# Will this change to a Trainium2 kernel pass its check?

The kernel runs 3 model parts in a row (fnetl, yuan, dsdec) on the 8 cores of one Trainium2 chip. It is written with Tile and Bass and kept as a source tree under src/, which a build step joins into one file. The check builds it, runs it in the instruction-level simulator with the race detector on, and compares the outputs with a reference. The source before the change passes.

## The change

~~~diff
--- a/src/fnetl/fold.py
+++ b/src/fnetl/fold.py
@@ -1,38 +1,31 @@
 import concourse.bass as bass
 from src.common import norms, tables
-from src.common.kinds import ALU, F32, P
+from src.common.kinds import ACT, ALU, F32, P
 from src.common.layout import cols
 from src.common.matmul import chain
-from src.fnetl.config import COLS, D, EPS, HALF, KT, NC, NT
+from src.fnetl.config import COLS, D, EPS, HALF, KT, NT
 def weights(ctx):
-    nc, w, upg, minus, consts = ctx.nc, ctx["f_up"], ctx["f_upg"], ctx["f_minus"], ctx.consts
+    nc, w, upg, consts = ctx.nc, ctx["f_up"], ctx["f_upg"], ctx.consts
     for k in range(KT):
         nc.vector.tensor_scalar(upg[:, k, :], w[:, k // 2, k % 2, :], consts.column("fnetl_g_a0", k), None, ALU.mult)
     nc.vector.tensor_copy(ctx["f_beta"][:].rearrange("p (c m) -> p c m", m=2), consts.tiles("fnetl_b_a0", KT))
-    sums = ctx.bank("colsum", [P, NC], F32)
-    chain(ctx, sums[:], [(consts.ones, upg[:, k, :]) for k in range(KT)])
-    nc.gpsimd.memset(minus[:], 0.0)
-    for row in (0, 32, 64):
-        nc.vector.tensor_scalar(minus[row : row + 1, :], sums[row : row + 1, :], -1.0, None, ALU.mult)
-    rest = minus[64:65, :]
-    nc.vector.scalar_tensor_tensor(rest, sums[64:65, :], -1.0, rest, ALU.mult, ALU.subtract)
-    bias = ctx.bank("bias", [P, NT], F32)
+    ps = ctx.bank("fold", [P, 2, NT], F32)
     for n in range(NT):
-        chain(ctx, bias[:, n : n + 1], [(cols(w[:, k // 2, k % 2, :], n), ctx["f_beta"][:, k : k + 1]) for k in range(KT)])
+        chain(ctx, ps[:, 0, n : n + 1], [(cols(w[:, k // 2, k % 2, :], n), ctx["f_beta"][:, k : k + 1]) for k in range(KT)])
+        chain(ctx, ps[:, 1, n : n + 1], [(cols(upg[:, k, :], n), consts.ones[:, :1]) for k in range(KT)])
     out = ctx["f_bias"][:].rearrange("p (c m) -> p c m", m=2)
-    nc.vector.tensor_tensor(out, bias[:].rearrange("p (c m) -> p c m", m=2), consts.tiles("fnetl_b_m0up", NT), ALU.add)
+    nc.vector.tensor_tensor(out, ps[:, 0].rearrange("p (c m) -> p c m", m=2), consts.tiles("fnetl_b_m0up", NT), ALU.add)
+    nc.vector.tensor_copy(ctx["f_colsum"][:], ps[:, 1])
 def stats(ctx):
-    nc, got, mean, rstd, tmp, mean3 = ctx.nc, ctx["f_sumsg"], ctx["f_mean"], ctx["f_rstd"], ctx["f_tmp"], ctx["f_mean3"]
+    nc, got, rstd, shift, tmp = ctx.nc, ctx["f_sumsg"], ctx["f_rstd"], ctx["f_shift"], ctx["f_tmp"]
     for par in (1, 0):
         first, second = (ctx.bank(n, [P, COLS], F32, "side") for n in ("s1", "s2"))
         for i, ps in enumerate((first, second)):
             nc.tensor.matmul(ps[:], lhsT=ctx["f_eight"][:], rhs=got[:, par, i, :], start=True, stop=True)
-        nc.vector.tensor_scalar(mean[:, par], first[:], 1.0 / D, None, ALU.mult)
-        nc.vector.tensor_tensor(tmp[:, par], mean[:, par], mean[:, par], ALU.mult)
+        nc.scalar.activation(tmp[:, par], first[:], ACT.Square, scale=1.0 / D)
         nc.vector.scalar_tensor_tensor(tmp[:, par], second[:], 1.0 / D, tmp[:, par], ALU.mult, ALU.subtract)
         norms.rsqrt(ctx, rstd[:, par], tmp[:, par], EPS)
-        nc.vector.tensor_copy(mean3[:, par, :], mean[:96, par])
-        nc.vector.tensor_tensor(mean3[32:64, par, :], mean[32:64, par], mean3[32:64, par, :], ALU.subtract)
+        nc.vector.scalar_tensor_tensor(shift[:, par], first[:], -1.0 / D, rstd[:, par], ALU.mult, ALU.mult)
     tables.use(ctx, tables.GELU)
 def residual(ctx):
     nc, consts = ctx.nc, ctx.consts
@@ -41,8 +34,8 @@
         own = bass.ds(ctx.me * HALF, HALF)
         def over(t):
             return t[:, par, own][:, None, :].to_broadcast([P, KT, HALF])
-        nc.vector.tensor_tensor(c[:], ctx[f"f_xg{par}"][:, :, own], over(ctx["f_mean"]), ALU.subtract)
-        nc.vector.tensor_tensor(c[:], c[:], over(ctx["f_rstd"]), ALU.mult)
+        nc.vector.tensor_tensor(c[:], ctx[f"f_xg{par}"][:, :, own], over(ctx["f_rstd"]), ALU.mult)
+        nc.vector.tensor_tensor(c[:], c[:], over(ctx["f_shift"]), ALU.add)
         nc.vector.tensor_tensor(four(c), four(c), consts.wide("fnetl_g_a0", KT, c), ALU.mult)
         nc.vector.tensor_tensor(four(c), four(c), consts.wide("fnetl_b_a0", KT, c), ALU.add)
         nc.vector.tensor_tensor(four(out), four(c), consts.wide("fnetl_b_m0down", KT, c), ALU.add)
--- a/src/fnetl/mix_time.py
+++ b/src/fnetl/mix_time.py
@@ -19,24 +19,28 @@
                 ctx.nc.tensor.transpose(ps[64 * i : 64 * i + 64, at : at + n], half, ident[:n, :n])
     evac.copy(ctx.nc, ctx[f"f_{name}T"][:, t, :], ps[:], "vector" if t % 2 else "scalar")
 def run(ctx):
-    nc, a, x = ctx.nc, ctx["f_a"], ctx["f_xT"]
-    for name in ("cos", "sin"):
+    a, cuts = ctx["f_a"], {par: slice(COLS * (1 - par), COLS * (1 - par) + COLS) for par in (1, 0)}
+    banks = {par: ctx.bank("y", [P, COLS], F32) for par in (1, 0)}
+    for i, name in enumerate(("cos", "sin")):
         for t in range(TT):
             turn(ctx, name, t)
+        for par in (1, 0):
+            pairs = [(a[:, t, i, :], ctx[f"f_{name}T"][:, t, cuts[par]]) for t in range(TT)]
+            chain(ctx, banks[par][:], pairs, start=i == 0, stop=i == 1)
+            if i:
+                finish(ctx, par, banks[par])
     for par in (1, 0):
-        ps, v = ctx.bank("y", [P, COLS], F32), ctx[f"f_v{par}"]
-        cut = slice(COLS * (1 - par), COLS * (1 - par) + COLS)
-        chain(ctx, ps[:], [(a[:, t, i, :], ctx[f"f_{n}T"][:, t, cut]) for i, n in enumerate(("cos", "sin")) for t in range(TT)])
-        own = x[:, bass.ds(ctx.me, 1)].rearrange("p o t n -> p (o t) n")
-        nc.vector.tensor_tensor(
-            v[:, :256].rearrange("p (t n) -> p t n", t=2), ps[:, :256].rearrange("p (t n) -> p t n", t=2), own[:, par:4:2, :], ALU.add
-        )
-        nc.vector.tensor_tensor(v[:, 256:], ps[:, 256:], own[:, 4, 64 * par : 64 * par + 64], ALU.add)
-        ctx.exchange.gather(f"f_xg{par}", v[:])
-        nc.vector.tensor_tensor(ctx[f"f_vq{par}"][:], v[:], v[:], ALU.mult)
-        for i, src in enumerate((v, ctx[f"f_vq{par}"])):
+        for i, src in enumerate((ctx[f"f_v{par}"], ctx[f"f_vq{par}"])):
             row = ctx.bank("sums", [1, COLS], F32)
-            nc.tensor.matmul(row[:], lhsT=ctx.consts.ones[:, :1], rhs=src[:], start=True, stop=True)
-            nc.scalar.copy(ctx["f_sums"][:, par, i, :], row[:])
+            ctx.nc.tensor.matmul(row[:], lhsT=ctx.consts.ones[:, :1], rhs=src[:], start=True, stop=True)
+            ctx.nc.scalar.copy(ctx["f_sums"][:, par, i, :], row[:])
     ctx.exchange.meet("f_sumsg", ctx["f_sums"][:])
+def finish(ctx, par, ps):
+    nc, v = ctx.nc, ctx[f"f_v{par}"]
+    own = ctx["f_xT"][:, bass.ds(ctx.me, 1)].rearrange("p o t n -> p (o t) n")
+    two = "p (t n) -> p t n"
+    nc.vector.tensor_tensor(v[:, :256].rearrange(two, t=2), ps[:, :256].rearrange(two, t=2), own[:, par:4:2, :], ALU.add)
+    nc.vector.tensor_tensor(v[:, 256:], ps[:, 256:], own[:, 4, 64 * par : 64 * par + 64], ALU.add)
+    ctx.exchange.gather(f"f_xg{par}", v[:])
+    nc.vector.tensor_tensor(ctx[f"f_vq{par}"][:], v[:], v[:], ALU.mult)
 
--- a/src/fnetl/mlp.py
+++ b/src/fnetl/mlp.py
@@ -8,7 +8,7 @@
     banks = []
     for n in range(NT):
         ps = ctx.bank("up", [P, COLS], F32)
-        chain(ctx, ps[:], [(cols(ctx["f_upg"][:, k, :], n), xg[:, k, :]) for k in range(KT)], stop=False)
+        chain(ctx, ps[:], [(cols(ctx["f_upg"][:, k, :], n), xg[:, k, :]) for k in range(KT)])
         banks.append(ps)
         if not stats:
             finish(ctx, par, n, ps, pre, hid)
@@ -18,9 +18,10 @@
             finish(ctx, par, n, ps, pre, hid)
 def finish(ctx, par, n, ps, pre, hid):
     nc = ctx.nc
-    nc.tensor.matmul(ps[:], lhsT=cols(ctx["f_minus"], n), rhs=ctx["f_mean3"][:, par, :], start=False, stop=True)
-    nc.vector.tensor_tensor(pre[:, n % 2, :], ps[:], ctx["f_rstd"][:, par], ALU.mult)
-    nc.scalar.activation(hid[:, n, :], pre[:, n % 2, :], ACT.Gelu_apprx_tanh, bias=ctx["f_bias"][:, n : n + 1])
+    out = pre[:, n % 2, :]
+    nc.vector.tensor_tensor(out, ps[:], ctx["f_rstd"][:, par], ALU.mult)
+    nc.vector.scalar_tensor_tensor(out, ctx["f_shift"][:, par], ctx["f_colsum"][:, n : n + 1], out, ALU.mult, ALU.add)
+    nc.scalar.activation(hid[:, n, :], out, ACT.Gelu_apprx_tanh, bias=ctx["f_bias"][:, n : n + 1])
 def down(ctx, par):
     nc, w, hid, part = ctx.nc, ctx["f_down"], ctx[f"f_hid{par}"], ctx[f"f_part{par}"]
     for m in range(KT):
--- a/src/fnetl/plan.py
+++ b/src/fnetl/plan.py
@@ -7,16 +7,15 @@
     for name in ("cos", "sin"):
         plan.tile(f"f_{name}T", [P, TT, T], "f_time", "f_time")
     plan.tile("f_upg", [P, KT, NC], "f_fold", "f_up0")
-    plan.tile("f_minus", [96, NC], "f_fold", "f_up0")
+    plan.tile("f_colsum", [P, NT], "f_fold", "f_up0", F32)
     plan.tile("f_bias", [P, NT], "f_fold", "f_up0", F32)
     plan.tile("f_beta", [P, KT], "f_fold", "f_fold")
     plan.tile("f_sums", [1, 2, 2, COLS], "f_time", "f_up1", F32)
     plan.tile("f_sumsg", [8, 2, 2, COLS], "start", "f_up1", F32)
     plan.tile("f_eight", [8, P], "start", "f_up1", F32)
-    plan.tile("f_mean", [P, 2, COLS], "f_up1", "f_up0", F32)
+    plan.tile("f_shift", [P, 2, COLS], "f_up1", "f_up0", F32)
     plan.tile("f_rstd", [P, 2, COLS], "f_up1", "f_up0", F32)
     plan.tile("f_tmp", [P, 2, COLS], "f_up1", "f_up1", F32)
-    plan.tile("f_mean3", [96, 2, COLS], "f_up1", "f_up0")
     plan.tile("f_y0g", [P, 8, KT, HALF], "late", "f_out0")
     plan.tile("f_y0c", [P, KT, 8 * HALF], "f_out0", "f_out0")
     plan.tile("f_rows1", [P, 3, 1024], "f_out1", "y_normed")
--- a/src/schedule.py
+++ b/src/schedule.py
@@ -44,7 +44,6 @@
     ("f_time", mix_time.run, CRITICAL),
     ("f_fold", fold.weights, FILLER),
     ("d_tables", d_prepare.tables, FILLER),
-    ("warm0", lambda ctx: warm(ctx, 12), FILLER),
     ("f_up1", lambda ctx: mlp.up(ctx, 1, fold.stats), CRITICAL),
     ("f_down1", lambda ctx: mlp.down(ctx, 1), CRITICAL),
     ("f_rest", fold.residual, FILLER),
@@ -54,7 +53,6 @@
     ("f_norm_b1", lambda ctx: norm_b.run(ctx, 1), CRITICAL),
     ("f_hand", hand_on, CRITICAL),
     ("f_down0", lambda ctx: mlp.down(ctx, 0), FILLER),
-    ("warm1", lambda ctx: warm(ctx, 12), FILLER),
     ("late", lambda ctx: ctx.exchange.open("late", LATE), CRITICAL),
     ("y_squares", qkv.squares, CRITICAL),
     ("y_fuse_v", lambda ctx: prepare.fuse(ctx, "y_wv", 1, 512), FILLER),
@@ -66,7 +64,6 @@
     ("y_project", project.run, CRITICAL),
     ("f_send0", f_output.send, FILLER),
     ("f_out1", f_output.odd, FILLER),
-    ("warm2", lambda ctx: warm(ctx, 8), FILLER),
     ("y_normed", ffn.normed, CRITICAL),
     ("y_glu", ffn.glu, CRITICAL),
     ("d_uk", d_prepare.turn_uk, FILLER),
@@ -84,16 +81,13 @@
     ("d_send", value.send, CRITICAL),
     ("y_reduce", ffn.reduce, FILLER),
     ("y_rows", y_output.rows, FILLER),
-    ("warm3", lambda ctx: warm(ctx, 6), FILLER),
     ("d_value", value.run, CRITICAL),
     ("d_project", value.project, CRITICAL),
     ("f_out0", f_output.even, FILLER),
-    ("warm4", lambda ctx: warm(ctx, 8), FILLER),
     ("d_x4", value.sum_parts, CRITICAL),
     ("y_out", y_output.send, FILLER),
     ("d_glu", d_ffn.glu, CRITICAL),
     ("d_down", d_ffn.down, CRITICAL),
-    ("warm5", lambda ctx: warm(ctx, 20), FILLER),
     ("d_out", d_ffn.out, CRITICAL),
 )
 def loads(ins):
~~~

## Review

The diff reorders src/fnetl/mix_time.py so that two "y" banks stay open across the turn calls for both cos and sin, and finish runs per parity. Starting from that hunk: which banks and tiles does turn use, in what order, and what does the old run look like around it?

~~~text
$ cat -n src/fnetl/mix_time.py | sed -n '1,46p'
1	import concourse.bass as bass
2	from src.common import evac
3	from src.common.kinds import ALU, BF16, F32, P
4	from src.common.layout import cols
5	from src.common.matmul import chain
6	from src.fnetl.config import COLS, T, TT
7	BLOCKS = [(c, m, 128 if c < 2 else 64) for m in (1, 0) for c in range(3)]
8	def turn(ctx, name, t):
9	    table, ident = ctx[f"f_{name}"], ctx.consts.ident
10	    ps = ctx.bank("tT", [P, T], BF16)
11	    for c, m, n in BLOCKS:
12	        at = COLS * (1 - m) + 128 * c
13	        rows = table[:n, c, m, :]
14	        if t < TT - 1:
15	            ctx.nc.tensor.transpose(ps[:, at : at + n], cols(rows, t), ident[:n, :n])
16	        else:
17	            for i in range(2):
18	                half = rows[:, 512 + i :: 2]
19	                ctx.nc.tensor.transpose(ps[64 * i : 64 * i + 64, at : at + n], half, ident[:n, :n])
20	    evac.copy(ctx.nc, ctx[f"f_{name}T"][:, t, :], ps[:], "vector" if t % 2 else "scalar")
21	def run(ctx):
22	    nc, a, x = ctx.nc, ctx["f_a"], ctx["f_xT"]
23	    for name in ("cos", "sin"):
24	        for t in range(TT):
25	            turn(ctx, name, t)
26	    for par in (1, 0):
27	        ps, v = ctx.bank("y", [P, COLS], F32), ctx[f"f_v{par}"]
28	        cut = slice(COLS * (1 - par), COLS * (1 - par) + COLS)
29	        chain(ctx, ps[:], [(a[:, t, i, :], ctx[f"f_{n}T"][:, t, cut]) for i, n in enumerate(("cos", "sin")) for t in range(TT)])
30	        own = x[:, bass.ds(ctx.me, 1)].rearrange("p o t n -> p (o t) n")
31	        nc.vector.tensor_tensor(
32	            v[:, :256].rearrange("p (t n) -> p t n", t=2), ps[:, :256].rearrange("p (t n) -> p t n", t=2), own[:, par:4:2, :], ALU.add
33	        )
34	        nc.vector.tensor_tensor(v[:, 256:], ps[:, 256:], own[:, 4, 64 * par : 64 * par + 64], ALU.add)
35	        ctx.exchange.gather(f"f_xg{par}", v[:])
36	        nc.vector.tensor_tensor(ctx[f"f_vq{par}"][:], v[:], v[:], ALU.mult)
37	        for i, src in enumerate((v, ctx[f"f_vq{par}"])):
38	            row = ctx.bank("sums", [1, COLS], F32)
39	            nc.tensor.matmul(row[:], lhsT=ctx.consts.ones[:, :1], rhs=src[:], start=True, stop=True)
40	            nc.scalar.copy(ctx["f_sums"][:, par, i, :], row[:])
41	    ctx.exchange.meet("f_sumsg", ctx["f_sums"][:])
~~~

turn asks ctx.bank for a "tT" bank on every call (line 10), five or so times per table, while the changed run asks for both "y" banks first and keeps them open. How does ctx.bank choose a bank, and with which pools or tags do the callers in src ask?

~~~text
$ grep -rnE 'def bank|\.bank\(|psum|PSUM|tile_pool' src
src/main.py:13:        tc.tile_pool(name="arena", bufs=1) as sbuf,
src/main.py:14:        tc.tile_pool(name="banks", bufs=1, space=bass.MemoryType.PSUM) as psum,
src/main.py:17:        ctx = Ctx(tc, tc.nc, ins, outs, Arena(sbuf, psum), schedule.plan(ins))
src/common/arena.py:41:    def __init__(self, sbuf, psum):
src/common/arena.py:42:        self.sbuf, self.psum = sbuf, psum
src/common/arena.py:51:    def bank(self, name, shape, dtype, ring):
src/common/arena.py:56:        return self.psum.tile(list(shape), dtype, name=self._name(name), offset=at * BANK)
src/common/order.py:3:    ps = ctx.bank("warm", [P, 512], F32, "side")
src/common/consts.py:24:            ps = ctx.bank("vec_ps", [P, self.total], BF16)
src/common/transposes.py:4:    ps = ctx.bank("rows", [n, tiles, P], BF16)
src/common/context.py:22:    def bank(self, name, shape, dtype, ring=None):
src/common/context.py:23:        return self.arena.bank(name, shape, dtype, ring or ("side" if self.filler else "main"))
src/common/norms.py:10:    ps = ctx.bank(name, [P, n], F32)
src/fnetl/mix_depth.py:16:    ps = ctx.bank("xT", [P, KT, P], BF16)
src/fnetl/mix_depth.py:21:    nc, a, ps = ctx.nc, ctx["f_a"], ctx.bank("a", [P, 2, P], F32)
src/fnetl/mlp.py:10:        ps = ctx.bank("up", [P, COLS], F32)
src/fnetl/mlp.py:27:        ps = ctx.bank("down", [P, 8, HALF], F32)
src/fnetl/mix_time.py:10:    ps = ctx.bank("tT", [P, T], BF16)
src/fnetl/mix_time.py:27:        ps, v = ctx.bank("y", [P, COLS], F32), ctx[f"f_v{par}"]
src/fnetl/mix_time.py:38:            row = ctx.bank("sums", [1, COLS], F32)
src/fnetl/fold.py:12:    sums = ctx.bank("colsum", [P, NC], F32)
src/fnetl/fold.py:19:    bias = ctx.bank("bias", [P, NT], F32)
src/fnetl/fold.py:27:        first, second = (ctx.bank(n, [P, COLS], F32, "side") for n in ("s1", "s2"))
src/fnetl/norm_b.py:10:    ps = ctx.bank("sum", [P, KT, HALF], F32)
src/dsdec/query.py:8:        ps = ctx.bank("x", [P, KT // 2, B], F32)
src/dsdec/query.py:19:    rot = ctx.bank("q_rot", [P, B], F32)
src/dsdec/query.py:22:    nope = ctx.bank("q_nope", [P, 2, B], F32)
src/dsdec/query.py:27:    lat = ctx.bank("q_lat", [P, CT, 2, B], F32)
src/dsdec/query.py:33:        ps = ctx.bank("q_turn", [64, B], F32)
src/dsdec/query.py:37:    down = ctx.bank("new", [KV, B], F32)
src/dsdec/newtoken.py:5:    ps = ctx.bank("new", [OWN, LAT + ROT], BF16, "side")
src/dsdec/newtoken.py:23:    ps = ctx.bank("newT", [P, CT + 1, OWN + 1], BF16, "side")
src/dsdec/ffn.py:12:        ps = ctx.bank(name, [P, len(F_TILES), B], F32)
src/dsdec/ffn.py:21:    ps = ctx.bank("down", [P, KT, B], F32)
src/dsdec/ffn.py:31:        ps = ctx.bank("y", [P, half, B], F32)
src/dsdec/prepare.py:30:        ps = ctx.bank("ukT", [P, LAT], BF16)
src/dsdec/prepare.py:39:        ps = ctx.bank("cacheT", [P, PAST], BF16)
src/dsdec/attend.py:28:    ctx.banks = [ctx.bank(f"s{j}", [LANES, 512 if j < 2 else 1], F32) for j in range(3)]
src/dsdec/attend.py:52:    ps = ctx.bank("pT", [P, ST, LANES], BF16)
src/dsdec/attend.py:57:    ps = ctx.bank("pnT", [OWN, LANES], BF16)
(58 lines in all)
~~~

Arena.bank at lines 51 to 56 of src/common/arena.py passes a fixed offset of at times BANK to psum.tile, so banks come from named rings. How many slots do "main" and "side" have, how does the ring advance, and how does the arena place SBUF tiles such as "f_colsum" and "f_shift"?

~~~text
$ cat -n src/common/arena.py | sed -n '1,60p'
1	import math
2	from src.common.kinds import BANK, BF16, width
3	CONSTS = 2_560
4	TOP = 212_736
5	BANKS = {"main": (0, 1, 2, 3, 4, 5), "side": (6, 7)}
6	def size(shape, dtype):
7	    return -(-math.prod(shape[1:]) * width(dtype) // 32) * 32
8	class Plan:
9	    def __init__(self, stages):
10	        self.index = {name: i for i, name in enumerate(stages)}
11	        self.items, self.at = {}, {}
12	    def tile(self, name, shape, first, last, dtype=BF16):
13	        assert name not in self.items, name
14	        life = self.index[first], self.index[last]
15	        assert life[0] <= life[1], (name, first, last)
16	        self.items[name] = (tuple(shape), dtype, life)
17	    def pack(self):
18	        short = []
19	        for power in (1.0, 0.5, 0.25, 2.0, 0.0, 0.75, 1.5, 3.0):
20	            short.append(self._first_fit(power))
21	            if short[-1] <= 0:
22	                return
23	        raise AssertionError(f"the plan is {min(short)} bytes too large")
24	    def _first_fit(self, power):
25	        def key(item):
26	            shape, dtype, (a, b) = item[1]
27	            return -size(shape, dtype) * (b - a + 2) ** power
28	        placed, over = [], 0
29	        for name, (shape, dtype, (a, b)) in sorted(self.items.items(), key=key):
30	            n, at = size(shape, dtype), CONSTS
31	            rivals = sorted((lo, hi) for lo, hi, x, y in placed if x <= b and a <= y)
32	            for lo, hi in rivals:
33	                if at + n <= lo:
34	                    break
35	                at = max(at, hi)
36	            over = max(over, at + n - TOP)
37	            placed.append((at, at + n, a, b))
38	            self.at[name] = at
39	        return over
40	class Arena:
41	    def __init__(self, sbuf, psum):
42	        self.sbuf, self.psum = sbuf, psum
43	        self.turns = {"main": 0, "side": 0}
44	        self.count = 0
45	    def _name(self, name):
46	        self.count += 1
47	        return f"{name}_{self.count}"
48	    def place(self, name, shape, dtype, at):
49	        assert at % 32 == 0 and 0 <= at and at + size(shape, dtype) <= TOP, (name, at)
50	        return self.sbuf.tile(list(shape), dtype, name=self._name(name), offset=at)
51	    def bank(self, name, shape, dtype, ring):
52	        assert math.prod(shape[1:]) * width(dtype) <= BANK, (name, shape)
53	        turn, banks = self.turns[ring], BANKS[ring]
54	        self.turns[ring] = turn + 1
55	        at = banks[turn % len(banks)]
56	        return self.psum.tile(list(shape), dtype, name=self._name(name), offset=at * BANK)
57	class Span:
58	    def __init__(self, start, end=TOP):
59	        self.at, self.end = start, end
60	    def take(self, shape, dtype):
~~~

The "main" ring has six banks taken round robin without regard to use (lines 5 and 51 to 56), so two early "y" banks may be handed to later "tT" requests: hazard one. Others: the SBUF packing with f_shift and f_colsum, chain's start flag, removed warm stages. From ctx.bank in the grep: how does src/common/context.py pick the ring and place tiles?

~~~text
$ cat -n src/common/context.py | sed -n '1,60p'
1	from dataclasses import dataclass, field
2	from typing import Any
3	@dataclass
4	class Ctx:
5	    tc: Any
6	    nc: Any
7	    ins: dict
8	    outs: list
9	    arena: Any
10	    plan: Any
11	    stream: Any = None
12	    exchange: Any = None
13	    consts: Any = None
14	    me: Any = None
15	    stage: str = ""
16	    table: str = ""
17	    filler: bool = False
18	    banks: list = ()
19	    new_rows: Any = None
20	    marks: dict = field(default_factory=dict)
21	    kept: dict = field(default_factory=dict)
22	    def bank(self, name, shape, dtype, ring=None):
23	        return self.arena.bank(name, shape, dtype, ring or ("side" if self.filler else "main"))
24	    def mark(self, inst):
25	        self.marks.setdefault(self.stage, inst.ins)
26	    def __getitem__(self, name):
27	        if name not in self.kept:
28	            shape, dtype, _ = self.plan.items[name]
29	            self.kept[name] = self.arena.place(name, shape, dtype, self.plan.at[name])
30	        return self.kept[name]
~~~

The same ring lines leave open how many "tT" requests fall between the opening of the "y" banks and their last use. That count is TT per table, with TT imported from src/fnetl/config.py; the diff also passes start and stop to chain. What values do TT, T, COLS and NT take, and does chain accept both flags?

~~~text
$ grep -rnE '^[A-Z_, ]*\b(TT|T|COLS|NT|NC|KT|BANK)\b[A-Z_, ]* =|def chain|start=|def warm' src
src/common/kinds.py:10:BANK = 2048
src/common/order.py:2:def warm(ctx, n):
src/common/order.py:5:        ctx.nc.tensor.matmul(ps[:], lhsT=ctx.consts.ident[:], rhs=ctx.consts.ones_wide[:], start=True, stop=True)
src/common/matmul.py:1:def chain(ctx, out, pairs, start=True, stop=True):
src/common/matmul.py:4:        inst = ctx.nc.tensor.matmul(out, lhsT=lhsT, rhs=rhs, start=start and i == 0, stop=stop and i == len(pairs) - 1)
src/fnetl/config.py:1:T, D, N = 640, 1024, 4096
src/fnetl/config.py:2:COLS = T // 2
src/fnetl/config.py:4:KT = D // 128
src/fnetl/config.py:5:TT = T // 128
src/fnetl/config.py:6:NC = N // 8
src/fnetl/config.py:7:NT = NC // 128
src/fnetl/mlp.py:21:    nc.tensor.matmul(ps[:], lhsT=cols(ctx["f_minus"], n), rhs=ctx["f_mean3"][:, par, :], start=False, stop=True)
src/fnetl/mix_time.py:39:            nc.tensor.matmul(row[:], lhsT=ctx.consts.ones[:, :1], rhs=src[:], start=True, stop=True)
src/fnetl/fold.py:29:            nc.tensor.matmul(ps[:], lhsT=ctx["f_eight"][:], rhs=got[:, par, i, :], start=True, stop=True)
src/dsdec/query.py:30:            nc.tensor.matmul(lat[:, c, i, :], lhsT=ctx["d_ukT"][:, i, c * P : (c + 1) * P], rhs=qn[:, i, :], start=True, stop=True)
src/dsdec/query.py:34:        nc.tensor.matmul(ps[:], lhsT=ctx["d_turn"][own, :], rhs=qr[own, :], start=True, stop=True)
src/dsdec/config.py:3:KT = D // 128
src/dsdec/attend.py:25:            inst = ctx.nc.tensor.matmul(out[lanes(b), :], lhsT=qcat[:n, c, b, :], rhs=rhs, start=c == 0, stop=c == CT)
src/dsdec/attend.py:67:            nc.tensor.matmul(out[lanes(b), :], lhsT=lhsT, rhs=rhs, start=t == 0, stop=t == ST)
src/yuan/config.py:2:T, D, F = 320, 2048, 5504
src/yuan/config.py:3:KT = D // 128
src/yuan/project.py:11:            chain(ctx, banks[m][:].rearrange("p r t -> p (r t)"), pairs, start=h == 0, stop=h == 1)
src/yuan/ffn.py:16:    chain(ctx, sums[:], [(ctx.consts.ones, sq[:, c, :]) for c in range(8)], start=m == 0, stop=m == 1)
src/yuan/attend.py:20:        nc.tensor.matmul(s[:n, :end], lhsT=qk[:, h, a:end], rhs=qk[:, 2 + h, :end], start=True, stop=False)
src/yuan/attend.py:21:        nc.tensor.matmul(s[:n, a:end], lhsT=ctx.consts.ident[:, :n], rhs=ctx["y_mask"][:, :n], start=False, stop=True)
src/yuan/attend.py:41:        nc.tensor.matmul(out[:, b:], lhsT=v[:nr, r, h * E : (h + 1) * E], rhs=pT[:nr, h, r, b:], start=r == 0, stop=r == 2)
~~~

TT is 640 // 128 = 5 and f_time lies in a CRITICAL row, likely the "main" ring. With six banks, counting from y par 1 at turn k, cos t=4 asks at k+6, the bank of y par 1, and sin t=0 at k+7, the bank of y par 0, both still to be used. How does the tile library treat a tile placed at an offset that a live tile holds?

~~~text
$ grep -rnE 'offset.*(overlap|alloc|slot|pool)|overlap|released?_|deadlock|def release|def tile\(|wait_for_release|stale' lib/concourse/tile.py
(library or docs, not printed)
~~~

lib/concourse/tile.py points to line 93, a slot state and a scheduling deadlock, and to a tile method at line 1581; how a fixed offset is ordered stays open. Following psum.tile with offset from src/common/arena.py line 56: which lines of the library's documents speak of tiles placed at an offset and of release by a later tile?

~~~text
$ grep -rnE 'offset=|fixed offset|at an offset|same offset|explicit offset|releases? (the|a|an|its|every)? ?(tile|old|previous|slot)|SlotDeadlock|class .*Deadlock' docs
(library or docs, not printed)
~~~

The grep in docs pointed to docs/trainium-docs/programming-models/02-tile.md, lines 29 and 48 to 65: tiles with offsets may overlap, and a tile's first write waits for the last use of those written there before. What follows when the older tile is still written and read after the newer one's first write, as with y par 0 and the sin t=0 bank?

~~~text
$ cat -n docs/trainium-docs/programming-models/02-tile.md | sed -n '44,70p'
(library or docs, not printed)
~~~

Lines 48 and 62 of that page show that a first write waits for the last use of tiles written earlier on its bytes, and that one case, an instruction reading one tile and writing another on its bytes, ends the compile as a deadlock; whether "earlier" means source order they do not show. Which lines of src decide the order in which the scheduler takes instructions, and set filler for a CRITICAL stage such as f_time?

~~~text
$ grep -rnE 'filler|CRITICAL =|FILLER =|priority|manual_schedule|reuse_waits|TileContext|auto_bufs|"f_time"|"f_colsum"|f_minus|f_mean|f_rstd' src
src/main.py:15:        tc.manual_schedule(engines=HAND_SET),
src/schedule.py:38:CRITICAL, FILLER = range(2)
src/schedule.py:44:    ("f_time", mix_time.run, CRITICAL),
src/schedule.py:111:        ctx.filler = kind == FILLER
src/common/context.py:17:    filler: bool = False
src/common/context.py:23:        return self.arena.bank(name, shape, dtype, ring or ("side" if self.filler else "main"))
src/fnetl/mlp.py:21:    nc.tensor.matmul(ps[:], lhsT=cols(ctx["f_minus"], n), rhs=ctx["f_mean3"][:, par, :], start=False, stop=True)
src/fnetl/mlp.py:22:    nc.vector.tensor_tensor(pre[:, n % 2, :], ps[:], ctx["f_rstd"][:, par], ALU.mult)
src/fnetl/plan.py:4:    plan.tile("f_xT", [P, KT, TT, P], "f_depth", "f_time")
src/fnetl/plan.py:6:    plan.tile("f_a", [P, TT, 2, P], "f_depth", "f_time")
src/fnetl/plan.py:8:        plan.tile(f"f_{name}T", [P, TT, T], "f_time", "f_time")
src/fnetl/plan.py:10:    plan.tile("f_minus", [96, NC], "f_fold", "f_up0")
src/fnetl/plan.py:13:    plan.tile("f_sums", [1, 2, 2, COLS], "f_time", "f_up1", F32)
src/fnetl/plan.py:16:    plan.tile("f_mean", [P, 2, COLS], "f_up1", "f_up0", F32)
src/fnetl/plan.py:17:    plan.tile("f_rstd", [P, 2, COLS], "f_up1", "f_up0", F32)
src/fnetl/plan.py:19:    plan.tile("f_mean3", [96, 2, COLS], "f_up1", "f_up0")
src/fnetl/plan.py:26:        plan.tile(f"f_v{par}", [P, COLS], "f_time", up)
src/fnetl/plan.py:27:        plan.tile(f"f_vq{par}", [P, COLS], "f_time", "f_time")
src/fnetl/fold.py:8:    nc, w, upg, minus, consts = ctx.nc, ctx["f_up"], ctx["f_upg"], ctx["f_minus"], ctx.consts
src/fnetl/fold.py:25:    nc, got, mean, rstd, tmp, mean3 = ctx.nc, ctx["f_sumsg"], ctx["f_mean"], ctx["f_rstd"], ctx["f_tmp"], ctx["f_mean3"]
src/fnetl/fold.py:44:        nc.vector.tensor_tensor(c[:], ctx[f"f_xg{par}"][:, :, own], over(ctx["f_mean"]), ALU.subtract)
src/fnetl/fold.py:45:        nc.vector.tensor_tensor(c[:], c[:], over(ctx["f_rstd"]), ALU.mult)
src/fnetl/loads.py:12:        return Load(f"f_{name}", (128, 3, 2, T), lambda t: [(t[:, :2], rows(src[:512, :])), (t[:64, 2], end)], "start", "f_time")
~~~

That page also leaves it to the library whether the older tile is the one written first in the source or the one scheduled first. Starting from the deadlock text on line 62 of that page: what do the library files say about slot order and program order?

~~~text
$ grep -rnE 'Deadlock detected|program order|source order|emission order|slot state|earlier tile|last use' lib/concourse
(library or docs, not printed)
~~~

The src lines put f_time at CRITICAL (line 44), set filler only for FILLER (line 111), and apply manual_schedule to the engines of HAND_SET (src/main.py line 15), so the y and tT requests use "main". Which engines does HAND_SET hold, and is the tensor engine among them?

~~~text
$ grep -rnE 'HAND_SET|EngineType\.' src
src/main.py:8:HAND_SET = {mybir.EngineType.PE, mybir.EngineType.Activation, mybir.EngineType.DVE, mybir.EngineType.SP}
src/main.py:15:        tc.manual_schedule(engines=HAND_SET),
~~~

The library grep pointed to lib/concourse/tile_scheduler_rust.pyi line 86, which speaks of the tags of tiles and releases, and of the part of program order in which a tile is used. Around it: does a tile on shared bytes take its slot in program order, so that the sin t=0 bank must wait for y par 0, or can the scheduler swap the two?

~~~text
$ cat -n lib/concourse/tile_scheduler_rust.pyi | sed -n '60,125p'
(library or docs, not printed)
~~~

HAND_SET (src/main.py line 8) includes PE, so the tensor engine falls under manual_schedule; the slot lines of tile_scheduler_rust.pyi did not show who takes a shared slot first, so that stays likely. The ring arithmetic and page line 48 decide the main hazard; SBUF packing, the fold banks and the removed warm stages stay open, at less weight. Does the build report a cycle of waits?

## Verdict

1. The change opens both "y" banks before the first turn and accumulates cos, then sin, into them. Before, each "y" bank was requested after both tables had been turned (mix_time.py lines 23 to 29).
2. f_time is CRITICAL (schedule.py line 44), so context.py line 23 gives it "main": six banks, handed out round robin without regard to use (arena.py lines 5 and 51 to 56). TT = 640 // 128 = 5.
3. Let y par 1 be turn k and y par 0 turn k+1. The cos requests take k+2 to k+6. The last, k+6, is the bank of y par 1, but there the cos t=4 tile is written first, and by line 48 of 02-tile.md the chain's first write to y par 1 waits until it is evacuated.
4. Sin t=0 takes k+7, the bank of y par 0, after the cos chain has written y par 0 and before the sin chain.
5. By line 48 of 02-tile.md the transpose of sin t=0 waits for the last use of y par 0. That use, in finish, follows the sin chain, which reads f_sinT from that transpose. This is a cycle. HAND_SET holds PE, so a swap of the two on the tensor engine is unlikely; the library lines read do not show the slot rule itself.
6. Chain accepts start and stop (matmul.py lines 1 to 4). SBUF packing, numerical results in fold.py and mlp.py, and the removed warm stages were not traced and stay open, with less weight. The deadlock weighs most.

Forecast: deadlock.

## The check

~~~text
tile_stack_fnetl_yuan_dsdec.py: 43 modules, 1384 lines
E   concourse.bass_interp.DeadlockException: Deadlock detected!
E   Tile y_wqk_87_646 (needed by I-2893, InstRemoteWaitInc from src/common/stream.py:30) is waiting for a slot of tag 'offset=33280 bytes=16384 bufs=1 align_bytes=32' of pool 'arena' (bufs=1); live tiles on the bytes of that tag's free slots: f_sin_17_163.
E   Tile tT_45_375 (needed by I-376, InstMatmult from src/fnetl/mix_time.py:15) is waiting for a slot of tag 'offset=10240 bytes=2048 bufs=1 align_bytes=32' of pool 'banks' (bufs=1); all of that tag's slots are held by y_38_317.
E   If the tiles on a line above must be live at the same time, raise bufs= for their tag or give some of them another tag.
E   If tiles on the same bytes must be live at the same time, give one of them other bytes, for example with offset= or a larger ring window.
Core 0 deadlocked waiting for tile slot y_wqk_87_646 (space=SB, bytes=2097152, tag=Some("offset=33280 bytes=16384 bufs=1 align_bytes=32_arena_95")) in I-2893
Core 0 deadlocked waiting for tile slot tT_45_375 (space=PSUM, bytes=262144, tag=Some("offset=10240 bytes=2048 bufs=1 align_bytes=32_banks_98")) in I-376
(cores stuck: [0]; every core's waits and its program are in check.log)
1 failed
~~~

## Finding the cause

The build confirms the cycle: tT_45 waits at offset 10240, held by y_38, and the message also names y_wqk waiting on f_sin, likely a consequence. A cure could move the "y" banks to the "side" ring, which FILLER stages use. From src/schedule.py line 111: in what order are stages emitted, and can a filler stage's bank request fall inside f_time?

~~~text
$ cat -n src/schedule.py | sed -n '30,109p'
30	    ctx.nc.gpsimd.memset(ctx["f_eight"][:], 1.0)
31	def hand_on(ctx):
32	    ctx.exchange.gather("y_x1", ctx["f_y0T1"][:])
33	EARLY = ("f_xg1", "f_xg0", "f_sumsg", "f_recv1", "f_recv0", "y_x1")
34	LATE = ("y_mixg0", "y_mixg1", "y_x2g0", "y_x2g1", "f_y0g")
35	LAST = ("y_lasts0", "y_lasts1", "d_paid", "y_recv0", "y_recv1", "d_ctxs", "d_x4s", "d_parts")
36	OUTPUT = (("y1_met", [40, 2048]),)
37	PIECES = [(b, c) for b in range(dsdec.OWN) for c in range(dsdec.CT + 1)]
38	CRITICAL, FILLER = range(2)
39	STAGES = (
40	    ("start", start, CRITICAL),
41	    ("warm", lambda ctx: warm(ctx, 12), FILLER),
42	    ("f_depth", mix_depth.run, CRITICAL),
43	    ("consts", lambda ctx: ctx.consts.turn(ctx), FILLER),
44	    ("f_time", mix_time.run, CRITICAL),
45	    ("f_fold", fold.weights, FILLER),
46	    ("d_tables", d_prepare.tables, FILLER),
47	    ("f_up1", lambda ctx: mlp.up(ctx, 1, fold.stats), CRITICAL),
48	    ("f_down1", lambda ctx: mlp.down(ctx, 1), CRITICAL),
49	    ("f_rest", fold.residual, FILLER),
50	    ("f_up0", lambda ctx: mlp.up(ctx, 0), FILLER),
51	    ("y_fuse", lambda ctx: prepare.fuse(ctx, "y_wqk", 2, 0), FILLER),
52	    ("y_tables", prepare.tables, FILLER),
53	    ("f_norm_b1", lambda ctx: norm_b.run(ctx, 1), CRITICAL),
54	    ("f_hand", hand_on, CRITICAL),
55	    ("f_down0", lambda ctx: mlp.down(ctx, 0), FILLER),
56	    ("late", lambda ctx: ctx.exchange.open("late", LATE), CRITICAL),
57	    ("y_squares", qkv.squares, CRITICAL),
58	    ("y_fuse_v", lambda ctx: prepare.fuse(ctx, "y_wv", 1, 512), FILLER),
59	    ("y_qk", qkv.qk, CRITICAL),
60	    ("y_rope1", qkv.rope_tables, CRITICAL),
61	    ("y_rope2", qkv.rope, CRITICAL),
62	    ("y_attend", attend.run, CRITICAL),
63	    ("f_norm_b0", lambda ctx: norm_b.run(ctx, 0), FILLER),
64	    ("y_project", project.run, CRITICAL),
65	    ("f_send0", f_output.send, FILLER),
66	    ("f_out1", f_output.odd, FILLER),
67	    ("y_normed", ffn.normed, CRITICAL),
68	    ("y_glu", ffn.glu, CRITICAL),
69	    ("d_uk", d_prepare.turn_uk, FILLER),
70	    ("last", lambda ctx: ctx.exchange.open("last", LAST, OUTPUT), CRITICAL),
71	    ("y_down", ffn.down, CRITICAL),
72	    ("d_cache0", lambda ctx: d_prepare.turn_cache(ctx, *PIECES[:6]), FILLER),
73	    ("d_sum", query.sum_last, CRITICAL),
74	    ("d_norm", query.norm, CRITICAL),
75	    ("d_cache1", lambda ctx: d_prepare.turn_cache(ctx, *PIECES[6:8]), FILLER),
76	    ("d_query", query.run, CRITICAL),
77	    ("y_scatter", ffn.scatter, FILLER),
78	    ("d_cache2", lambda ctx: d_prepare.turn_cache(ctx, *PIECES[8:]), FILLER),
79	    ("d_scores", d_attend.scores, CRITICAL),
80	    ("d_attend", d_attend.run, CRITICAL),
81	    ("d_send", value.send, CRITICAL),
82	    ("y_reduce", ffn.reduce, FILLER),
83	    ("y_rows", y_output.rows, FILLER),
84	    ("d_value", value.run, CRITICAL),
85	    ("d_project", value.project, CRITICAL),
86	    ("f_out0", f_output.even, FILLER),
87	    ("d_x4", value.sum_parts, CRITICAL),
88	    ("y_out", y_output.send, FILLER),
89	    ("d_glu", d_ffn.glu, CRITICAL),
90	    ("d_down", d_ffn.down, CRITICAL),
91	    ("d_out", d_ffn.out, CRITICAL),
92	)
93	def loads(ins):
94	    return f_loads.loads(ins) + y_loads.loads(ins) + d_loads.loads(ins)
95	def plan(ins):
96	    made = Plan([name for name, *_ in STAGES])
97	    f_plan.tiles(made)
98	    y_plan.tiles(made)
99	    d_plan.tiles(made)
100	    plan_loads(made, loads(ins))
101	    made.pack()
102	    return made
103	def run(ctx):
104	    for ctx.stage, stage, kind in STAGES:
105	        ctx.filler = kind == FILLER
106	        stage(ctx)
107	        ctx.stream.issue(ctx.stage)
108	    ctx.exchange.close()
~~~

The same message names two tiles, tT_45 and y_38, whose numbers come from the counter in src/common/arena.py. Which lines of src use the "side" ring by name, so that a move there can be judged?

~~~text
$ grep -rnE '"side"|set_order|add_dep|after\(|before\(|marks|ctx\.mark' src
src/common/arena.py:5:BANKS = {"main": (0, 1, 2, 3, 4, 5), "side": (6, 7)}
src/common/arena.py:43:        self.turns = {"main": 0, "side": 0}
src/common/stream.py:23:        mark = self.ctx.marks.get(stage)
src/common/order.py:3:    ps = ctx.bank("warm", [P, 512], F32, "side")
src/common/matmul.py:6:            ctx.mark(inst)
src/common/context.py:20:    marks: dict = field(default_factory=dict)
src/common/context.py:23:        return self.arena.bank(name, shape, dtype, ring or ("side" if self.filler else "main"))
src/common/context.py:25:        self.marks.setdefault(self.stage, inst.ins)
src/fnetl/fold.py:22:        first, second = (ctx.bank(n, [P, COLS], F32, "side") for n in ("s1", "s2"))
src/dsdec/newtoken.py:5:    ps = ctx.bank("new", [OWN, LAT + ROT], BF16, "side")
src/dsdec/newtoken.py:23:    ps = ctx.bank("newT", [P, CT + 1, OWN + 1], BF16, "side")
src/dsdec/attend.py:26:            ctx.mark(inst)
src/yuan/ffn.py:19:    sums = ctx.bank("ss2", [P, T], F32, "side")
src/yuan/qkv.py:43:        ps = ctx.bank("v", [P, 256], F32, "side")
~~~

Stages are emitted one after another (lines 104 to 107), and no "side" request by name stands in mix_time.py, so the two "y" tiles could take banks 6 and 7 undisturbed within f_time. chain marks an instruction, and stream.py line 23 uses it; the change moves the first chain before the sin turns. What does that mark order, and can it trap y_wqk?

~~~text
$ cat -n src/common/stream.py | sed -n '1,50p'
1	from dataclasses import dataclass
2	from typing import Any, Callable
3	from concourse import mybir
4	from src.common.kinds import BF16
5	RING = 8
6	DATA = mybir.DependencyInfo(mybir.DependencyClass.Sync, mybir.DependencyReason.DATA)
7	@dataclass
8	class Load:
9	    name: str
10	    shape: tuple
11	    fill: Callable
12	    first: str
13	    last: str
14	    dtype: Any = BF16
15	class Stream:
16	    def __init__(self, ctx, loads):
17	        self.ctx, self.turn = ctx, 0
18	        self.sems = [ctx.tc.alloc_semaphore(f"stream{i}") for i in range(RING)]
19	        self.filed = {}
20	        for load in loads:
21	            self.filed.setdefault(load.first, []).append(load)
22	    def issue(self, stage):
23	        mark = self.ctx.marks.get(stage)
24	        for load in self.filed.pop(stage, ()):
25	            self._start(load, mark)
26	    def _start(self, load, mark):
27	        tc, tile, sem = self.ctx.tc, self.ctx[load.name], self.sems[self.turn % RING]
28	        self.turn += 1
29	        parts = load.fill(tile)
30	        with tc.tile_critical(name=f"load_{load.name}", done={(sem, 16 * len(parts)): [tile[:]]}) as section:
31	            for out, src in parts:
32	                self.ctx.nc.sync.dma_start(out=out, in_=src).then_inc(sem, 16)
33	        if mark is not None:
34	            tc.add_manual_dep(section, mark.name, DATA, reason=f"{load.name} starts with a stage")
35	def plan_loads(plan, loads):
36	    for load in loads:
37	        plan.tile(load.name, load.shape, load.first, load.last, load.dtype)
~~~

matmul.py line 6 also sets a mark in chain, whose condition the printed lines do not show, and the message has y_wqk waiting on f_sin. Which line of src/common/matmul.py decides when chain marks, and does it pick the first or the last matmul?

~~~text
$ grep -rnE . src/common/matmul.py
1:def chain(ctx, out, pairs, start=True, stop=True):
2:    pairs = list(pairs)
3:    for i, (lhsT, rhs) in enumerate(pairs):
4:        inst = ctx.nc.tensor.matmul(out, lhsT=lhsT, rhs=rhs, start=start and i == 0, stop=stop and i == len(pairs) - 1)
5:        if i == 0:
6:            ctx.mark(inst)
~~~

stream.py lines 22 to 34 show that loads depend on the mark of their stage, and matmul.py lines 5 and 6 show that chain marks the first matmul of a chain. Neither line closes a cycle through f_sin, so the y_wqk wait is likely a consequence. Does the build pass once the two "y" tiles are requested from "side"?

The message says that tT_45, first written by the transpose at mix_time.py line 15, waits at PSUM offset 10240, bank 5, held by y_38. The change requests both "y" banks ahead of the turns, in the six-bank "main" ring (arena.py lines 5 and 53 to 55). Five cos requests follow (TT = 640 // 128), so the seventh request after y par 1, for sin t=0, gets the bank of y par 0. Its cos chain has already written that bank, and finish reads it after the sin chain, which needs f_sinT from this transpose. Each waits for the other. The hoisted banks line of run set it off; f_sin then stays in use, which likely keeps y_wqk waiting.

~~~diff
--- a/src/fnetl/mix_time.py
+++ b/src/fnetl/mix_time.py
@@ -20,7 +20,7 @@
     evac.copy(ctx.nc, ctx[f"f_{name}T"][:, t, :], ps[:], "vector" if t % 2 else "scalar")
 def run(ctx):
     a, cuts = ctx["f_a"], {par: slice(COLS * (1 - par), COLS * (1 - par) + COLS) for par in (1, 0)}
-    banks = {par: ctx.bank("y", [P, COLS], F32) for par in (1, 0)}
+    banks = {par: ctx.bank("y", [P, COLS], F32, "side") for par in (1, 0)}
     for i, name in enumerate(("cos", "sin")):
         for t in range(TT):
             turn(ctx, name, t)
~~~

The two "y" tiles take banks 6 and 7, which no other request within f_time uses, so the cycle in the build should go and the later "side" requests should wait for finish. The simulator should likely then pass; the numerical results of the changed fold are the remaining doubt.

~~~text
tile_stack_fnetl_yuan_dsdec.py: 43 modules, 1384 lines
Relative error of output 0 in the simulator: 4.028e-03
Relative error of output 1 in the simulator: 7.251e-03
Relative error of output 2 in the simulator: 8.254e-03
1 passed
~~~

## Why

In src/fnetl/mix_time.py the changed run requests both "y" banks before the turns. The six-bank "main" ring in src/common/arena.py goes round robin, so after five cos "tT" requests the one for sin t=0 gets the bank of y par 0. The par 0 cos chain has already written it; by 02-tile.md, the first write of a tile placed with offset= waits for the last use of tiles that were written on those bytes before. That use, in finish, follows the sin chain, which needs this transpose. The build stopped with tT_45 waiting for y_38's slot. Moving only the two "y" requests to "side" passed; y_wqk's wait was not isolated.

In these runs, a partly summed "y" bank handed to a tile its remaining sums needed failed; "y" banks requested after all turns, or from the other ring, held.

Read before the verdict: src/fnetl/mix_time.py:1-46, src/common/arena.py:1-60, src/common/context.py:1-60, docs/trainium-docs/programming-models/02-tile.md:44-70, lib/concourse/tile_scheduler_rust.pyi:60-125.
